# Will this change to a Trainium2 kernel pass its check?

The kernel runs 3 model parts in a row (nomic, lumina, bloom560) on the 8 cores of one Trainium2 chip. It is written with Tile and Bass and kept as a source tree under src/, which a build step joins into one file. The check builds it, runs it in the instruction-level simulator with the race detector on, and compares the outputs with a reference. The source before the change passes.

## The change

~~~diff
--- a/src/common/exchange.py
+++ b/src/common/exchange.py
@@ -27,17 +27,16 @@
         out, sem = self._out_and_sem(name)
         inc = self.cc.remote_dma_broadcast_einops(out, src, remote_sem=sem, **{form: pattern})
         self.cc.wait_inc(sem, inc, acquire=[out])
-    def send_to_first(self, sources, store=None):
+    def send_to_first(self, name, src, store):
+        (out, sem), n = self._out_and_sem(name), src.shape[0]
         for arm in self.k.tc.SwitchCoreId([EngineType.Pool, EngineType.SP], n=ARMS):
             rank = arm.logical % CORES
-            for name, src in sources.items():
-                (out, sem), n, to = self._out_and_sem(name), src.shape[0], _address(arm, 0)
-                if rank == 0:
-                    self.cc.wait_inc(sem, sum(_mask(arm, r).bit_count() for r in range(1, CORES)), acquire=[out])
-                else:
-                    self.cc.remote_dma(out[n * rank : n * rank + n, :], src, remote_sem=sem, pid=to.pnc, routing_id=to.rid, dma_engine_mask=_mask(arm, rank))
-            if rank == 0 and store:
+            if rank == 0:
+                self.cc.wait_inc(sem, sum(_mask(arm, r).bit_count() for r in range(1, CORES)), acquire=[out])
                 store()
+            else:
+                to = _address(arm, 0)
+                self.cc.remote_dma(out[n * rank : n * rank + n, :], src, remote_sem=sem, pid=to.pnc, routing_id=to.rid, dma_engine_mask=_mask(arm, rank))
     def _out_and_sem(self, name):
         return self.outs[name], self.cc.sems[list(self.transfers).index(name)]
     def close(self):
--- a/src/schedule.py
+++ b/src/schedule.py
@@ -55,7 +55,7 @@
 def lumina(k, ex):
     with section(k, "lumina_qkv"):
         l_qkv.run(k)
-    ex.send_to_first({"y0": k.at("n_y0")[:].rearrange("p h c -> p (h c)")}, lambda: store_y0(k, ex))
+    ex.send_to_first("y0", k.at("n_y0")[:].rearrange("p h c -> p (h c)"), lambda: store_y0(k, ex))
     ex.next_group()
     with section(k, "lumina_attention"):
         setup.load(k)
@@ -103,21 +103,22 @@
             pass
     ex.send("b_mix", k.at("b_mix")[:])
     ex.send("sum2", flat(k.at("l_part0")))
-    ex.send_to_first({"y1_0": k.at("l_rows0")[:]})
+    send_y1(k, ex, 0)
     with section(k, "lumina_ffn3"):
         side = both(l_ffn.rows(k, 1), after(12, l_ffn.rows(k, 2)), after(9, b_ffn.steps(k)))
         l_ffn.hidden(k, 3, side)
         l_ffn.down(k, 3, side)
     ex.send("sum3", flat(k.at("l_part1")))
+    send_y1(k, ex, 1)
     with section(k, "bloom_parts"):
         for _ in side:
             pass
     ex.send("b_parts", k.at("b_part")[:])
-    ex.send_to_first({f"y1_{q}": k.at(f"l_rows{q}")[:] for q in (1, 2)}, lambda: [store_y1(k, ex, q) for q in range(3)])
+    send_y1(k, ex, 2)
     with section(k, "lumina_rows3"):
         for _ in l_ffn.rows(k, 3, 3):
             pass
-    ex.send_to_first({"y1_3": k.at("l_rows3")[:]}, lambda: store_y1(k, ex, 3))
+    send_y1(k, ex, 3)
     with section(k, "bloom_final"):
         final.run(k)
     k.nc.scalar.dma_start(k.outs[2][:, :], k.at("b_y2")[:])
@@ -127,8 +128,9 @@
     return part[:].rearrange("p r b j -> p r (b j)")
 def quarter(k, q):
     return k.outs[1][:, :].rearrange("(h r j) c -> h r j c", h=2, r=8)[q // 2, :, q % 2 * 32 : q % 2 * 32 + 32, :]
-def store_y1(k, ex, q):
-    k.nc.sync.dma_start(quarter(k, q)[1:], ex.outs[f"y1_{q}"].rearrange("(r j) c -> r j c", r=8)[1:])
+def send_y1(k, ex, q):
+    rows = ex.outs[f"y1_{q}"].rearrange("(r j) c -> r j c", r=8)
+    ex.send_to_first(f"y1_{q}", k.at(f"l_rows{q}")[:], lambda: k.nc.sync.dma_start(quarter(k, q)[1:], rows[1:]))
 def store_own_y0(k):
     out, y0 = k.outs[0], k.at("n_y0")
     for h in range(2):
~~~

## Review

The diff replaces one grouped send of y1 quarters 1 and 2 by separate send_y1 blocks and stores each quarter right after its own wait. What do lines 1 to 60 of src/common/exchange.py show about transfers, semaphores, groups and closing?

~~~text
$ cat -n src/common/exchange.py | sed -n '1,70p'
1	from contextlib import ExitStack
2	from concourse.libnrt import PhysicalAddress, get_dma_mask_from_physical, logical_to_physical_core_id
3	from concourse.mybir import EngineType
4	CORES = 8
5	ARMS = 256
6	ALL = [list(range(CORES))]
7	GATHER, SCATTER = ("R p c -> S p R c", "repeat"), ("R p s f -> s p R f", "rearrange")
8	FIRST = ("to core 0", None)
9	GROUPS = (
10	    {"mod": ("l_mod", GATHER), "n_mix": ("n_recv", SCATTER), "z": ("l_zs", GATHER), "y0": ("y0_rows", FIRST)},
11	    {"l_mix": ("l_recv", SCATTER), "x16": ("b_x16s", GATHER), **{f"h2_{q}": (f"l_h2_{q}", GATHER) for q in range(4)},
12	     "b_part0": ("b_px", GATHER), "sum0": ("l_sum0", SCATTER), "sum1": ("l_sum1", SCATTER)},
13	    {"b_mix": ("b_every", GATHER), "b_parts": ("b_parts", GATHER), "sum2": ("l_sum2", SCATTER), "sum3": ("l_sum3", SCATTER),
14	     **{f"y1_{q}": (f"y1_rows{q}", FIRST) for q in range(4)}},
15	)
16	class Exchange:
17	    def __init__(self, k, dram):
18	        self.k, self.dram, self.stack, self.group = k, dram, ExitStack(), -1
19	    def next_group(self):
20	        self.stack.close()
21	        self.group += 1
22	        self.transfers = GROUPS[self.group]
23	        self.outs = {name: self.dram[buf][:, :] if buf in self.dram else self.k.at(buf)[:] for name, (buf, _) in self.transfers.items()}
24	        self.cc = self.stack.enter_context(self.k.tc.collective(replica_groups=ALL, shared_outs=list(self.outs.values()), sems=len(self.outs)))
25	    def send(self, name, src):
26	        pattern, form = self.transfers[name][1]
27	        out, sem = self._out_and_sem(name)
28	        inc = self.cc.remote_dma_broadcast_einops(out, src, remote_sem=sem, **{form: pattern})
29	        self.cc.wait_inc(sem, inc, acquire=[out])
30	    def send_to_first(self, sources, store=None):
31	        for arm in self.k.tc.SwitchCoreId([EngineType.Pool, EngineType.SP], n=ARMS):
32	            rank = arm.logical % CORES
33	            for name, src in sources.items():
34	                (out, sem), n, to = self._out_and_sem(name), src.shape[0], _address(arm, 0)
35	                if rank == 0:
36	                    self.cc.wait_inc(sem, sum(_mask(arm, r).bit_count() for r in range(1, CORES)), acquire=[out])
37	                else:
38	                    self.cc.remote_dma(out[n * rank : n * rank + n, :], src, remote_sem=sem, pid=to.pnc, routing_id=to.rid, dma_engine_mask=_mask(arm, rank))
39	            if rank == 0 and store:
40	                store()
41	    def _out_and_sem(self, name):
42	        return self.outs[name], self.cc.sems[list(self.transfers).index(name)]
43	    def close(self):
44	        self.stack.close()
45	def _physical(arm, rank):
46	    return logical_to_physical_core_id(arm.logical - arm.logical % CORES + rank, int(arm) // 128)
47	def _address(arm, rank):
48	    return PhysicalAddress.from_phys(_physical(arm, rank))
49	def _mask(arm, rank):
50	    return get_dma_mask_from_physical(_physical(arm, rank), _physical(arm, 0))
~~~

Lines 31 to 40 open one core switch over the Pool and SP engines per send; rank 0 waits, other ranks send. What order of sections, sends and groups does src/schedule.py show in its lines 1 to 80?

~~~text
$ cat -n src/schedule.py | sed -n '1,80p'
1	from src.bloom import attend as b_attend
2	from src.bloom import cache, final, first, setup
3	from src.bloom import ffn as b_ffn
4	from src.common import consts, heads
5	from src.common.arena import SLAB
6	from src.common.core import Core
7	from src.common.exchange import Exchange
8	from src.common.names import BF
9	from src.common.plan import loads, whole
10	from src.common.section import section
11	from src.common.warm import warm
12	from src.lumina import attend as l_attend
13	from src.lumina import ffn as l_ffn
14	from src.lumina import fold, mod, z
15	from src.lumina import inputs as l_inputs
16	from src.lumina import oproj as l_oproj
17	from src.lumina import qkv as l_qkv
18	from src.nomic import attend, ffn, inputs, oproj, output, qkv
19	def nomic(k, ex):
20	    with section(k, "nomic_qkv"):
21	        inputs.load_weights(k)
22	        inputs.load(k)
23	        k.nc.scalar.preload_act_table_set(k.EXP_LN)
24	        consts.fill(k)
25	        consts.load(k)
26	        heads.fill(k)
27	        k.stream.feed()
28	        warm(k, 7, 14)
29	        qkv.run(k)
30	        consts.table(k, 4)
31	        mod.silu(k)
32	        k.nc.scalar.preload_act_table_set(k.EXP_LN)
33	        fold.fill(k)
34	    with section(k, "nomic_attention"):
35	        attend.run(k)
36	    ex.send("n_mix", k.at("n_send")[:])
37	    with section(k, "modulation"):
38	        mod.product(k, 5)
39	    ex.send("mod", k.at("l_own")[:])
40	    with section(k, "nomic_tail"):
41	        heads.clear_max(k)
42	        warm(k, 7, 8)
43	        oproj.run(k)
44	        ffn.run(k)
45	        k.nc.scalar.preload_act_table_set(k.EXP_LN)
46	        z.run(k)
47	    ex.send("z", k.at("l_z")[:].rearrange("p b c -> p (b c)"))
48	    with section(k, "nomic_rows"):
49	        l_inputs.load(k)
50	        fold.bias(k, 6)
51	        l_inputs.tables(k)
52	        output.run(k)
53	        warm(k, 7, 22)
54	    store_own_y0(k)
55	def lumina(k, ex):
56	    with section(k, "lumina_qkv"):
57	        l_qkv.run(k)
58	    ex.send_to_first({"y0": k.at("n_y0")[:].rearrange("p h c -> p (h c)")}, lambda: store_y0(k, ex))
59	    ex.next_group()
60	    with section(k, "lumina_attention"):
61	        setup.load(k)
62	        setup.constants(k)
63	        cache.load(k)
64	        l_attend.run(k)
65	    ex.send("l_mix", k.at("l_mix")[:])
66	    with section(k, "lumina_oproj"):
67	        setup.run(k, 1)
68	        l_oproj.run(k)
69	    for q in range(4):
70	        with section(k, f"lumina_h{q}"):
71	            l_oproj.quarter(k, q)
72	        ex.send(f"h2_{q}", k.at(f"l_h{q}")[:].rearrange("p b j -> p (b j)"))
73	    ex.send("x16", k.at("b_x16")[:].rearrange("p b t -> p (b t)"))
74	    with section(k, "bloom_keys"):
75	        cache.keys(k, range(8, 16), 2, act_only=True)
76	        warm(k, 4, 8)
77	def after(n, side):
78	    for _ in range(n):
79	        yield
80	    yield from side
~~~

What do the lines of src/schedule.py from 80 to 150 show about the sections between the sends, the generator side and the store helpers?

~~~text
$ cat -n src/schedule.py | sed -n '80,150p'
80	    yield from side
81	def both(*sides):
82	    while [side for side in sides if next(side, side) is not side]:
83	        yield
84	def lumina_ffn_and_bloom(k, ex):
85	    with section(k, "lumina_ffn0"):
86	        l_ffn.take(k)
87	        side = first.steps(k)
88	        l_ffn.hidden(k, 0, side)
89	        l_ffn.down(k, 0, side)
90	    ex.send("b_part0", k.at("b_part0")[:].rearrange("p b t -> p (b t)"))
91	    ex.send("sum0", flat(k.at("l_part0")))
92	    side = after(8, b_attend.steps(k))
93	    with section(k, "lumina_ffn1"):
94	        l_ffn.hidden(k, 1, side)
95	        l_ffn.down(k, 1, side)
96	    ex.send("sum1", flat(k.at("l_part1")))
97	    ex.next_group()
98	    with section(k, "lumina_ffn2"):
99	        rows = l_ffn.rows(k, 0)
100	        l_ffn.hidden(k, 2, both(side, rows))
101	        l_ffn.down(k, 2, both(side, rows))
102	        for _ in both(side, rows):
103	            pass
104	    ex.send("b_mix", k.at("b_mix")[:])
105	    ex.send("sum2", flat(k.at("l_part0")))
106	    ex.send_to_first({"y1_0": k.at("l_rows0")[:]})
107	    with section(k, "lumina_ffn3"):
108	        side = both(l_ffn.rows(k, 1), after(12, l_ffn.rows(k, 2)), after(9, b_ffn.steps(k)))
109	        l_ffn.hidden(k, 3, side)
110	        l_ffn.down(k, 3, side)
111	    ex.send("sum3", flat(k.at("l_part1")))
112	    with section(k, "bloom_parts"):
113	        for _ in side:
114	            pass
115	    ex.send("b_parts", k.at("b_part")[:])
116	    ex.send_to_first({f"y1_{q}": k.at(f"l_rows{q}")[:] for q in (1, 2)}, lambda: [store_y1(k, ex, q) for q in range(3)])
117	    with section(k, "lumina_rows3"):
118	        for _ in l_ffn.rows(k, 3, 3):
119	            pass
120	    ex.send_to_first({"y1_3": k.at("l_rows3")[:]}, lambda: store_y1(k, ex, 3))
121	    with section(k, "bloom_final"):
122	        final.run(k)
123	    k.nc.scalar.dma_start(k.outs[2][:, :], k.at("b_y2")[:])
124	    for q in range(4):
125	        k.nc.scalar.dma_start(quarter(k, q)[0], k.at(f"l_rows{q}")[:])
126	def flat(part):
127	    return part[:].rearrange("p r b j -> p r (b j)")
128	def quarter(k, q):
129	    return k.outs[1][:, :].rearrange("(h r j) c -> h r j c", h=2, r=8)[q // 2, :, q % 2 * 32 : q % 2 * 32 + 32, :]
130	def store_y1(k, ex, q):
131	    k.nc.sync.dma_start(quarter(k, q)[1:], ex.outs[f"y1_{q}"].rearrange("(r j) c -> r j c", r=8)[1:])
132	def store_own_y0(k):
133	    out, y0 = k.outs[0], k.at("n_y0")
134	    for h in range(2):
135	        k.nc.scalar.dma_start(out[256 + 512 * h : 320 + 512 * h, :], y0[0:64, h, :])
136	        k.nc.scalar.dma_start(out[128 * h : 128 * h + 16, :], y0[64:80, h, :])
137	def store_y0(k, ex):
138	    rows, out = ex.outs["y0"].rearrange("(r j) (h c) -> r j h c", r=8, h=2), k.outs[0]
139	    for h in range(2):
140	        k.nc.sync.dma_start(out[320 + 512 * h : 768 + 512 * h, :].rearrange("(r j) c -> r j c", r=7), rows[1:, 0:64, h, :])
141	        k.nc.sync.dma_start(out[128 * h + 16 : 128 * h + 128, :].rearrange("(r j) c -> r j c", r=7), rows[1:, 64:80, h, :])
142	def run(tc, ins, outs):
143	    nc = tc.nc
144	    base = (nc.sbuf_base + 31) // 32 * 32
145	    dram = {name: nc.dram_tensor(name, [n, 1536], BF) for name, n in (("y0_rows", 640), *((f"y1_rows{q}", 256) for q in range(4)))}
146	    with nc.sbuf_tensor("slab", [128, SLAB // 2], BF), tc.manual_schedule():
147	        k = Core(tc, ins, outs, base, whole())
148	        k.stream.add(*loads(ins))
149	        ex = Exchange(k, dram)
150	        ex.next_group()
~~~

Lines 111 to 116 let bloom_parts drain the side generator before y1_1 left; the changed kernel sends y1_1 before that drain. Hazards named: l_rows1 not finished at its send, SP blocked earlier on core 0, memory of l_rows shared with others, and semaphore counts. What steps does rows in src/lumina/ffn.py take?

~~~text
$ cat -n src/lumina/ffn.py | sed -n '1,80p'
1	from src.common.names import ADD, BF, MUL, TANH
2	from src.lumina.config import FB, KB
3	from src.lumina.mod import mod
4	def take(k):
5	    units = {n: [k.stream.take(f"l_{n}", *([None] if n == "down" else [])) for _ in range(3)] for n in ("gate", "up", "down")}
6	    k.t["l_units"] = units
7	    k.t["l_gate"], k.t["l_up"] = (lambda b, f, n=n: units[n][b // 4][:, b % 4, f * 128 : f * 128 + 128] for n in ("gate", "up"))
8	    k.t["l_down"] = lambda b, o: units["down"][o // 4][:, b, o % 4 * 128 : o % 4 * 128 + 128]
9	def hidden(k, q, side):
10	    nc, pe, act, dve = k.nc, k.pe, k.act, k.dve
11	    x, hid = k.at(f"l_h2_{q}")[:].rearrange("p r (b j) -> p b r j", b=KB), k.at(f"l_hid{q % 2}")
12	    act_free = k.t.get(f"l_hid_free{q % 2}")
13	    for f in range(FB):
14	        i = f % 2
15	        banks, done = (4 + i, 6 + i), []
16	        tanh, silu = k.at(f"l_tanh{i}"), k.at(f"l_silu{i}")
17	        for bank, w in zip(banks, (k.t["l_gate"], k.t["l_up"])):
18	            ps = k.bank(bank)[:, 0:256]
19	            pe.wait(k.free[bank])
20	            for b in range(KB):
21	                inst = nc.tensor.matmul(ps, w(b, f), x[:, b], start=b == 0, stop=b == KB - 1)
22	            done.append(pe.tick(inst))
23	            if bank == banks[0]:
24	                t = act.do([done[0], k.t.get(f"l_tanh{i}")], nc.scalar.activation, tanh[:], ps, TANH, scale=0.5)
25	                s = k.free[bank] = k.t[f"l_tanh{i}"] = dve.do([t], nc.vector.scalar_tensor_tensor, silu[:], tanh[:], 1.0, ps, ADD, MUL)
26	            next(side, None)
27	        if (q, f) == (3, FB - 1):
28	            for unit in k.t["l_units"]["gate"] + k.t["l_units"]["up"]:
29	                k.stream.release(unit, done[1])
30	        k.free[banks[1]] = k.t["l_hid"] = dve.do([s, done[1], act_free], nc.vector.scalar_tensor_tensor, hid[:, f, :], silu[:], 0.5, ps, MUL, MUL)
31	def down(k, q, side):
32	    nc, pe, act = k.nc, k.pe, k.act
33	    part, hid = k.at(f"l_part{q % 2}"), k.at(f"l_hid{q % 2}")
34	    pe.wait(k.t["l_hid"], *(unit.ready for unit in k.t["l_units"]["down"]))
35	    for o in range(0, KB, 2):
36	        bank = 4 + o // 2 % 4
37	        pe.wait(k.free[bank])
38	        for i in range(2):
39	            for b in range(FB):
40	                inst = nc.tensor.matmul(k.bank(bank)[:, 256 * i : 256 * i + 256], k.t["l_down"](b, o + i), hid[:, b, :], start=b == 0, stop=b == FB - 1)
41	        done = pe.tick(inst)
42	        src = k.bank(bank).rearrange("p (o r j) -> p o r j", o=2, r=8)
43	        k.free[bank] = act.do([done], nc.scalar.copy, part[:, :, o : o + 2, :].rearrange("p r o j -> p o r j"), src)
44	        next(side, None)
45	    k.t[f"l_hid_free{q % 2}"] = done
46	def rows(k, q, pe_bank=None):
47	    nc, pe, act, dve = k.nc, k.pe, k.act, k.dve
48	    parts, yT, x = k.at(f"l_sum{q}"), k.at(f"l_yT{q % 2}"), k.at("l_res")[:, :, 32 * q : 32 * q + 32]
49	    bank = pe_bank or 3
50	    if pe_bank:
51	        total = k.bank(bank)[:, 0:384]
52	        pe.wait(k.free[bank])
53	        for r in range(8):
54	            inst = nc.tensor.matmul(total, k.ident, parts[:, r, :], start=r == 0, stop=r == 7)
55	        done = pe.tick(inst)
56	    else:
57	        s = k.at("l_s")
58	        total = s[:, 0, :]
59	        for n in range(4):
60	            dve.do([], nc.vector.tensor_tensor, s[:, n, :], parts[:, n, :], parts[:, n + 4, :], ADD)
61	            yield
62	        for n, m in ((0, 2), (1, 3), (0, 1)):
63	            done = dve.do([dve.now], nc.vector.tensor_tensor, s[:, n, :], s[:, n, :], s[:, m, :], ADD)
64	            yield
65	    gate = mod(k, 5).unsqueeze(2).to_broadcast([128, KB, 32])
66	    k.free[bank] = done = dve.do([done, k.free[bank], k.t.get(f"l_y{q % 2}")], nc.vector.tensor_tensor, k.at(f"l_y{q % 2}")[:], total.rearrange("p (b j) -> p b j", b=KB), gate, MUL)
67	    yield
68	    ready = k.t[f"l_y{q % 2}"] = dve.do([done, k.t.get(f"l_yT{q % 2}")], nc.vector.tensor_tensor, yT[:], k.at(f"l_y{q % 2}")[:], x, ADD)
69	    yield
70	    for half in range(2):
71	        yield
72	        ps = k.bank(bank, BF)[0:32, 0:768]
73	        pe.wait(ready, k.free[bank])
74	        for i in range(6):
75	            inst = nc.tensor.transpose(ps[:, 128 * i : 128 * i + 128], yT[:, 6 * half + i, :], k.ident)
76	        lane, copy = (act, nc.scalar.copy) if half else (dve, nc.vector.tensor_copy)
77	        k.t[f"l_yT{q % 2}"] = pe.tick(inst)
78	        ready = k.free[bank] = lane.do([k.t[f"l_yT{q % 2}"]], copy, k.at(f"l_rows{q}")[:, 768 * half : 768 * half + 768], ps)
~~~

The placement of the row tiles decides the sharing hazard. Which lines of src/ name l_rows, y1_rows, bloom_parts, lumina_ffn3 or lumina_rows3?

~~~text
$ grep -rnE 'l_rows|y1_|bloom_parts|lumina_ffn3|lumina_rows3|bloom_final' src
src/schedule.py:106:    ex.send_to_first({"y1_0": k.at("l_rows0")[:]})
src/schedule.py:107:    with section(k, "lumina_ffn3"):
src/schedule.py:112:    with section(k, "bloom_parts"):
src/schedule.py:116:    ex.send_to_first({f"y1_{q}": k.at(f"l_rows{q}")[:] for q in (1, 2)}, lambda: [store_y1(k, ex, q) for q in range(3)])
src/schedule.py:117:    with section(k, "lumina_rows3"):
src/schedule.py:120:    ex.send_to_first({"y1_3": k.at("l_rows3")[:]}, lambda: store_y1(k, ex, 3))
src/schedule.py:121:    with section(k, "bloom_final"):
src/schedule.py:125:        k.nc.scalar.dma_start(quarter(k, q)[0], k.at(f"l_rows{q}")[:])
src/schedule.py:131:    k.nc.sync.dma_start(quarter(k, q)[1:], ex.outs[f"y1_{q}"].rearrange("(r j) c -> r j c", r=8)[1:])
src/schedule.py:145:    dram = {name: nc.dram_tensor(name, [n, 1536], BF) for name, n in (("y0_rows", 640), *((f"y1_rows{q}", 256) for q in range(4)))}
src/common/plan.py:11:    over = pack(end(kept), ("l_sum0", (128, 8, 384), BF), ("l_rows0", (32, 1536), BF))
src/common/plan.py:28:    rows = {f"l_rows{q}": Buffer(recv2[n].at, [32, 1536], BF) for q, n in ((1, "l_mix"), (2, "b_px"), (3, "b_x16s"))}
src/common/exchange.py:14:     **{f"y1_{q}": (f"y1_rows{q}", FIRST) for q in range(4)}},
src/lumina/ffn.py:78:        ready = k.free[bank] = lane.do([k.t[f"l_yT{q % 2}"]], copy, k.at(f"l_rows{q}")[:, 768 * half : 768 * half + 768], ps)
~~~

Lines 57 to 78 of src/lumina/ffn.py finish row quarter 1 at its twelfth resumption if all yields count: four, three, one, one and two, then the end. src/common/plan.py lines 11 and 28 place l_rows buffers over other buffers. Who else lies there?

~~~text
$ cat -n src/common/plan.py | sed -n '1,80p'
1	from src.bloom import plan as bloom
2	from src.common.arena import SLAB, Buffer, end, pack
3	from src.common.names import BF, F32
4	from src.lumina import plan as lumina
5	from src.nomic import plan as nomic
6	SLOTS, KEPT = 28, range(10, 21)
7	def whole():
8	    const = pack(0, ("ident", (128, 128), BF), ("ones", (128, 128), BF), ("rows", (128, 128), BF), ("table", (128, 128), F32), ("eps", (128, 2), F32))
9	    kept = lumina.persist(end(const))
10	    folded = lumina.folded(end(kept))
11	    over = pack(end(kept), ("l_sum0", (128, 8, 384), BF), ("l_rows0", (32, 1536), BF))
12	    recv1 = pack(end(folded), ("l_zs", (128, 8, 768), BF), ("n_recv", (96, 8, 160), BF))
13	    recv2 = pack(
14	        end(folded), ("b_x16s", (128, 8, 128), F32), ("b_px", (128, 8, 128), F32), ("b_every", (128, 8, 16), BF), ("l_mix", (128, 8, 192), BF), ("b_parts", (128, 8, 128), F32),
15	    )
16	    heads = pack(
17	        max(end(recv1), end(recv2)), ("qT", (128, 3, 1024), BF), ("kT", (128, 3, 1280), BF), ("v", (128, 10, 3, 65), BF),
18	        *((f"{n}{i}", s, t) for i in range(2) for n, s, t in (("part", (128, 4, 3), F32), ("negm", (128, 4), BF), ("recip", (128, 4), F32))),
19	    )
20	    ring = pack(SLAB - SLOTS * 4096, *((f"ring{i}", (128, 2048), BF) for i in range(SLOTS)))
21	    first = nomic.work(end(heads))
22	    second = lumina.work(heads["qT"].at, end(heads))
23	    low = bloom.persist(end(second))
24	    third = {**bloom.work(end(low))}
25	    sum1 = pack(end(third), ("l_sum1", (128, 8, 384), BF))
26	    h = pack(ring[f"ring{KEPT.stop}"].at, ("l_recv", (128, 8, 192), BF), *((f"l_h2_{q}", (128, 8, 384), BF) for q in range(4)))
27	    n_w = {"n_w": Buffer(folded["l_w"].at, [128, 3, 6, 192], BF)}
28	    rows = {f"l_rows{q}": Buffer(recv2[n].at, [32, 1536], BF) for q, n in ((1, "l_mix"), (2, "b_px"), (3, "b_x16s"))}
29	    late = {f"l_sum{q}": Buffer(h[f"l_h2_{q - 2}"].at, [128, 8, 384], BF) for q in (2, 3)}
30	    assert end(over) <= end(folded) and end(first) <= ring["ring0"].at and end(h) <= SLAB
31	    assert end(sum1) <= ring[f"ring{KEPT.start}"].at, f"{end(sum1)} past slot {KEPT.start} at {ring[f'ring{KEPT.start}'].at}"
32	    parts = [const, kept, folded, over, recv1, recv2, heads, first, second, low, third, sum1, ring, h, late, n_w, rows]
33	    out = {name: b for part in parts for name, b in part.items()}
34	    assert sum(map(len, parts)) == len(out), "two buffers of one name"
35	    return out
36	def loads(ins):
37	    n_o, n_ffn = nomic.loads(ins)
38	    l_qkv, l_o, l_ffn = lumina.loads(ins)
39	    return lumina.loads_mod(ins) + n_o + n_ffn[:18] + l_qkv + n_ffn[18:], l_o + l_ffn + bloom.loads(ins)
~~~

The order of engines across a section boundary decides whether l_rows1 is finished before its send reads it. What does src/common/section.py order at entry and at exit?

~~~text
$ cat -n src/common/section.py | sed -n '1,80p'
1	from contextlib import contextmanager
2	@contextmanager
3	def section(k, name):
4	    done = {}
5	    with k.tc.tile_critical(name=name, done=done):
6	        yield
7	        k.pool.wait(k.pe.now, k.act.now, k.dve.now, k.pool.now)
8	        k.nc.gpsimd.nop().then_inc(k.mark, 1)
9	        aps = (getattr(x, "bass_ap", None) for inst in k.nc.cur_bb.bb.instructions for x in (*inst.ins, *inst.outs))
10	        used = {ap.tensor.name for ap in aps if ap is not None}
11	        done[k.mark, 1] = [t[:] for t in (*k.arena.tensors.values(), *k.arena.psum) if t.name in used]
~~~

Sections end by a Pool increment of mark after PE, ACT, DVE and Pool. That covers l_rows1 if its copies lie in lumina_ffn3. Which lines of docs/ state rules on critical sections, done, the join of arms, or DMA lanes?

~~~text
$ grep -rnE 'tile_critical|done=|SwitchCoreId|manual_schedule|the join|DMA lane|lanes' docs
(library or docs, not printed)
~~~

The sync queue matters since the stores now stand on it earlier on core 0. Which lines of src/ start copies, feed the stream, or wait on the sp lane?

~~~text
$ grep -rnE 'dma_start|\.feed\(|k\.sp\b|nc\.sync|nc\.gpsimd|k\.pool\b|transpose\(' src
src/bloom/final.py:12:        inst = nc.tensor.transpose(ps[:, b * 128 : b * 128 + 128], k.at("b_yT")[:, b, :], k.ident)
src/bloom/setup.py:6:    sem.tick(k.nc.sync.dma_start(k.at("b_slope")[:], k.ins["bloom560_slope"][:].unsqueeze(1)))
src/bloom/setup.py:7:    k.t["b_small"] = sem.tick(k.nc.sync.dma_start(k.at("b_bv")[:], k.ins["bloom560_b_v"][:].unsqueeze(0)))
src/bloom/setup.py:9:    nc, pool, bias = k.nc, k.pool, k.at("b_bias")
src/bloom/setup.py:10:    k.t["b_dist"] = pool.do([pool.now], nc.gpsimd.iota, bias[:].rearrange("p (j n) -> p j n", j=4), [[-1, 4], [-4, 128]], base=S, channel_multiplier=0, allow_small_or_imprecise_dtypes=True)
src/bloom/setup.py:11:    k.t["b_zero"] = pool.do([pool.now], nc.gpsimd.memset, k.at("b_qbd")[:], 0.0)
src/bloom/cache.py:12:                k.t[buf] = sem.tick(k.nc.sync.dma_start(to, ap))
src/bloom/cache.py:21:                inst = nc.tensor.transpose(ps[64 * h : 64 * h + 64, j, :], src[:, b, h, j, :], k.ident)
src/bloom/attend.py:55:        inst = nc.tensor.transpose(tp[:, j, :], pn[:, 128 * j : 128 * j + 128], k.ident[0:32, 0:32])
src/schedule.py:27:        k.stream.feed()
src/schedule.py:123:    k.nc.scalar.dma_start(k.outs[2][:, :], k.at("b_y2")[:])
src/schedule.py:125:        k.nc.scalar.dma_start(quarter(k, q)[0], k.at(f"l_rows{q}")[:])
src/schedule.py:131:    k.nc.sync.dma_start(quarter(k, q)[1:], ex.outs[f"y1_{q}"].rearrange("(r j) c -> r j c", r=8)[1:])
src/schedule.py:135:        k.nc.scalar.dma_start(out[256 + 512 * h : 320 + 512 * h, :], y0[0:64, h, :])
src/schedule.py:136:        k.nc.scalar.dma_start(out[128 * h : 128 * h + 16, :], y0[64:80, h, :])
src/schedule.py:140:        k.nc.sync.dma_start(out[320 + 512 * h : 768 + 512 * h, :].rearrange("(r j) c -> r j c", r=7), rows[1:, 0:64, h, :])
src/schedule.py:141:        k.nc.sync.dma_start(out[128 * h + 16 : 128 * h + 128, :].rearrange("(r j) c -> r j c", r=7), rows[1:, 64:80, h, :])
src/common/section.py:7:        k.pool.wait(k.pe.now, k.act.now, k.dve.now, k.pool.now)
src/common/section.py:8:        k.nc.gpsimd.nop().then_inc(k.mark, 1)
src/common/core.py:13:            Lane(tc, e, n) for e, n in ((nc.tensor, "pe"), (nc.scalar, "act"), (nc.vector, "dve"), (nc.gpsimd, "pool"), (nc.sync, "sp"))
src/common/stream.py:24:        lane = lane or self.k.sp
src/common/stream.py:38:                self.ready[i] = self.sems[self.slot[i]].tick(lane.engine.dma_start(dst, src))
src/common/stream.py:50:        self.feed()
src/common/consts.py:14:    nc, pool = k.nc, k.pool
src/common/consts.py:16:    zero = pool.tick(nc.gpsimd.memset(ident, 0.0))
src/common/consts.py:17:    pool.tick(nc.gpsimd.memset(k.at("ones")[:], 1.0))
src/common/consts.py:19:        pool.tick(nc.gpsimd.memset(k.at("eps")[:, i : i + 1], eps))
src/common/consts.py:21:    k.t["const"] = pool.tick(nc.gpsimd.affine_select(out=ident, in_=ident, compare_op=mybir.AluOpType.not_equal, fill=1.0, base=0, pattern=[[-1, 128]], channel_multiplier=1))
src/common/consts.py:27:        k.t["rows"] = sem.tick(k.nc.gpsimd.dma_start(k.at("rows")[first : first + n, :], src.rearrange("(n p) -> n p", p=128)))
src/common/consts.py:32:    dve.wait(pe.tick(nc.tensor.transpose(ps, k.at("rows")[0:ROWS, :], k.ident[0:ROWS, 0:ROWS])))
src/common/heads.py:2:    nc, dve, pool = k.nc, k.dve, k.pool
src/common/heads.py:5:    pool.do([zeroed, pool.now], nc.gpsimd.memset, k.at("kT")[64:65, :, :], 1.0)
src/common/heads.py:6:    k.t["ones"] = pool.do([pool.now], nc.gpsimd.memset, k.at("v")[:, :, :, 64:65], 1.0)
src/common/heads.py:9:    k.t["zeroed"] = k.pool.do([k.pe.now, k.pool.now], k.nc.gpsimd.memset, k.at("qT")[64:65, :, :], 0.0)
src/common/heads.py:10:def transpose(k, rot, both, t, bank, ready):
src/common/heads.py:16:            inst = nc.tensor.transpose(ps[:, h, :], rot[:, 2 * h : 2 * h + 2, :].rearrange("p n e -> p (n e)"), k.ident)
src/common/heads.py:19:        nc.tensor.transpose(ps[:, 0, :], rot[:, 0:2, :].rearrange("p n e -> p (n e)"), k.ident)
src/common/heads.py:20:        inst = nc.tensor.transpose(ps[0:64, 1, :], rot[:, 2, :], k.ident)
src/nomic/output.py:11:            inst = nc.tensor.transpose(ps[:, i, :], y0T[:, i, 80 * h : 80 * h + 80], k.ident)
src/nomic/inputs.py:7:            ticket = sem.tick(engine.dma_start(dst[:, t0:t1, :], rows.rearrange("(t p) c -> p t c", p=128)))
(62 lines in all)
~~~

By line 184 of docs/trainium-docs/programming-models/02-tile.md, every engine issues its instructions in written order in a manual region opened without engines=. Do lines 118 to 195 of that page let arms or SP hold up a section in a cycle?

~~~text
$ cat -n docs/trainium-docs/programming-models/02-tile.md | sed -n '118,196p'
(library or docs, not printed)
~~~

The number of resumptions in lumina_ffn3 is two per value of f below FB plus one per pair below KB, by lines 13 to 26 and 35 to 44 of src/lumina/ffn.py, and the twelfth resumption of row quarter 1 must fall inside lumina_ffn3. What values do FB and KB have in src/lumina/config.py, and so how many resumptions do hidden and down give?

~~~text
$ cat -n src/lumina/config.py | sed -n '1,25p'
1	ALL8 = ("core_a", "core_b", "hbm")
2	SHARDS = {
3	    "lumina_w_mod": (None, ALL8),
4	    "lumina_b_mod": (ALL8,),
5	    "lumina_w_q": (None, ALL8),
6	    "lumina_w_k": (None, ALL8),
7	    "lumina_w_v": (None, ALL8),
8	    "lumina_w_gate": (None, ALL8),
9	    "lumina_w_up": (None, ALL8),
10	    "lumina_w_down": (ALL8,),
11	}
12	T, D, FF = 1024, 1536, 4096
13	KB = D // 128
14	FB = 4
15	HEADS = 3
16	QT = KT = 8
17	OWN = 128
18	EPS = 1e-6
~~~

D is 1536, so KB is 12 and ffn3 gives fourteen resumptions: twice FB, which is 4, plus six; row quarter 1 needs twelve. The numeric mask counts stay unread. Does the changed kernel pass with the early y1_1 send and the earlier stores?

## Verdict

1. The change gives each y1 quarter its own switch with an in-arm store on core 0, and moves y1_1 from after b_parts to after sum3.
2. Early source: the weightiest risk. l_rows1 was followed by the bloom_parts drain; now it must be finished in lumina_ffn3. src/lumina/ffn.py 13-26 and 35-44 give 2*4+6=14 resumptions (FB 4, KB 1536/128). rows(k, 1) needs 4+3+1+1+2 yields plus the end: 12. section.py 7-11 makes mark cover PE, ACT and DVE, so Tile makes the send wait. Closed.
3. Memory: plan.py 28 puts l_rows1 on l_mix; schedule.py 125 reads it at the end in both versions. The send only moves earlier. Closed.
4. Deadlock: core 0's SP now meets the y1_0 and y1_1 stores earlier. On core 0 b_mix and sum2 (104-105) are written ahead of both sends, and sum3 (111) ahead of y1_1; the other cores' y1_0 and y1_1 sends need nothing core 0 sends later. Stream loads are delayed, not in a cycle. Closed.
5. Counts: exchange.py 41-42 keeps one slot per y1 quarter, and the sum of masks and senders is unchanged. Numeric masks and join padding were not read: open, but store_y0 and y1_3 have this form, so a fault is unlikely.
6. Outcome: likely passes.

Forecast: passes.

## The check

~~~text
tile_stack_nomic_lumina_bloom560.py: 45 modules, 1607 lines
Relative error of output 0 in the simulator: 3.199e-03
Relative error of output 1 in the simulator: 3.839e-03
Relative error of output 2 in the simulator: 5.302e-03
1 passed
~~~

## What the pass rests on

The run passed with output 1 at 3.839e-03. The choice that weighs most is that row quarter 1 ends at resumption 12 of 14, before the early y1_1 send; a start three resumptions later would leave the second half of l_rows1 unwritten at that send. Which lines of lib/concourse state how a read of bytes from another tensor is reported?

~~~text
$ grep -rnE 'potentially conflicting|uninitialized' lib/concourse
(library or docs, not printed)
~~~

The buffer l_mix lies under l_rows1 by src/common/plan.py line 28. Which lines of src/ write or read l_mix, l_yT and l_s, so that a later start of row quarter 1 can be judged for side effects?

~~~text
$ grep -rnE '"l_mix"|l_yT|"l_s"|l_recv' src
src/schedule.py:65:    ex.send("l_mix", k.at("l_mix")[:])
src/common/plan.py:14:        end(folded), ("b_x16s", (128, 8, 128), F32), ("b_px", (128, 8, 128), F32), ("b_every", (128, 8, 16), BF), ("l_mix", (128, 8, 192), BF), ("b_parts", (128, 8, 128), F32),
src/common/plan.py:26:    h = pack(ring[f"ring{KEPT.stop}"].at, ("l_recv", (128, 8, 192), BF), *((f"l_h2_{q}", (128, 8, 384), BF) for q in range(4)))
src/common/plan.py:28:    rows = {f"l_rows{q}": Buffer(recv2[n].at, [32, 1536], BF) for q, n in ((1, "l_mix"), (2, "b_px"), (3, "b_x16s"))}
src/common/exchange.py:11:    {"l_mix": ("l_recv", SCATTER), "x16": ("b_x16s", GATHER), **{f"h2_{q}": (f"l_h2_{q}", GATHER) for q in range(4)},
src/lumina/plan.py:28:    last = pack(tail["l_c"].at, ("l_y0", (128, KB, 32), F32), ("l_y1", (128, KB, 32), F32), ("l_yT0", (128, KB, 32), BF), ("l_yT1", (128, KB, 32), BF))
src/lumina/plan.py:29:    sums = pack(tail["l_hid1"].end, ("l_s", (128, 4, KB * 32), F32))
src/lumina/ffn.py:48:    parts, yT, x = k.at(f"l_sum{q}"), k.at(f"l_yT{q % 2}"), k.at("l_res")[:, :, 32 * q : 32 * q + 32]
src/lumina/ffn.py:57:        s = k.at("l_s")
src/lumina/ffn.py:68:    ready = k.t[f"l_y{q % 2}"] = dve.do([done, k.t.get(f"l_yT{q % 2}")], nc.vector.tensor_tensor, yT[:], k.at(f"l_y{q % 2}")[:], x, ADD)
src/lumina/ffn.py:77:        k.t[f"l_yT{q % 2}"] = pe.tick(inst)
src/lumina/ffn.py:78:        ready = k.free[bank] = lane.do([k.t[f"l_yT{q % 2}"]], copy, k.at(f"l_rows{q}")[:, 768 * half : 768 * half + 768], ps)
src/lumina/oproj.py:10:    flat = k.at("l_recv")[:].rearrange("p r e -> p (r e)")
~~~

The src/ lines place l_rows1 on l_mix, and l_s has no second copy, yet a delay of three resumptions ends its use before row quarter 2 starts at resumption 13. What does the check report when row quarter 1 starts three resumptions later?

The early y1_1 send rests on rows(k, 1) finishing inside lumina_ffn3: the generator needs 12 resumptions and hidden and down give 14. Starting it with after(3, ...) makes it need 15, so the ACT copy of half 1 moves to bloom_parts, behind the send. The send then reads columns 768 to 1535 of l_rows1 before any copy wrote them; those bytes lie on l_mix. The sends of the other cores should be reported as a bad read, or likely give a wrong output 1.

~~~diff
--- a/src/schedule.py
+++ b/src/schedule.py
@@ -105,7 +105,7 @@
     ex.send("sum2", flat(k.at("l_part0")))
     send_y1(k, ex, 0)
     with section(k, "lumina_ffn3"):
-        side = both(l_ffn.rows(k, 1), after(12, l_ffn.rows(k, 2)), after(9, b_ffn.steps(k)))
+        side = both(after(3, l_ffn.rows(k, 1)), after(12, l_ffn.rows(k, 2)), after(9, b_ffn.steps(k)))
         l_ffn.hidden(k, 3, side)
         l_ffn.down(k, 3, side)
     ex.send("sum3", flat(k.at("l_part1")))
~~~

The build should succeed and the run should fail with a bad read: the y1_1 remote copy would read the second half of l_rows1, bytes last written through another tensor, likely l_mix, on a core other than core 0.

~~~text
tile_stack_nomic_lumina_bloom560.py: 45 modules, 1607 lines
E   concourse.bass_interp.WorkerFailure: Worker process crashed during simulation: 2 (exit code 1), 5 (exit code 1), 7 (exit code 1), 8 (exit code 1)
E   Worker 2 raised RuntimeError: Attempt to read data for sbuf tensor timed_kernel/l_rows1_6205 (id: 193) accessed memory that's potentially conflicting with
E     - timed_kernel/l_mix_3360 (debug: Some(OpDebugInfo(OpDebugInfoData { op_name: None, tensorizer_id: None, filename: Some("tile_stack_nomic_lumina_bloom560.py"), lineno: Some(39), bass_funcname: Some("common_arena__Arena.at"), kernel_name: Some("test_tile_stack_nomic_lumina_bloom560:timed_kernel"), 
E    [len(self.mem_ids) = 202]
E   caused by RuntimeError: in instruction I-6223: OpDebugInfo(OpDebugInfoData { op_name: None, tensorizer_id: None, filename: Some("tile_stack_nomic_lumina_bloom560.py"), lineno: Some(411), bass_funcname: Some("common_exchange__Exchange.send_to_first"), kernel_name: Some("test_tile_stack_nomic_lumina_bloom560:timed_kernel"), 
E   (The other workers' errors are in this exception's `raised`, and on stderr.)
1 failed
~~~

## Why

In src/schedule.py the changed kernel sends y1_1 before bloom_parts drains the side generator. In src/lumina/ffn.py, rows(k, 1) needs 12 resumptions to write both halves of l_rows1, and hidden and down in lumina_ffn3 give 14, so both copies are traced ahead of the send; this version passed. With after(3, ...) around rows(k, 1) the count becomes 15, and worker 2, core 1, failed in send_to_first on a read of l_rows1 reported as potentially conflicting with l_mix, at whose address src/common/plan.py places l_rows1. The runs do not isolate the earlier stores on the sync queue or the semaphore counts. In these runs the send of l_rows1 held where both its half copies were traced before it, and failed where the second was traced after it.

Read before the verdict: src/common/exchange.py:1-70, src/schedule.py:1-80, src/schedule.py:80-150, src/lumina/ffn.py:1-80, src/common/plan.py:1-80, src/common/section.py:1-80, docs/trainium-docs/programming-models/02-tile.md:118-196, src/lumina/config.py:1-25.
